# Will this change to a Trainium2 kernel pass its check?

The kernel runs 3 model parts in a row (tinystar, lstm, stablelm) on the 8 cores of one Trainium2 chip. It is written with Tile and Bass and kept as a source tree under src/, which a build step joins into one file. The check builds it, runs it in the instruction-level simulator with the race detector on, and compares the outputs with a reference. The source before the change passes.

## The change

~~~diff
--- a/src/common/norm.py
+++ b/src/common/norm.py
@@ -1,6 +1,7 @@
+from src.common import transpose
+from src.common.arena import Span
 from src.common.kit import ACT, ALU, BF16, F32
-from src.common.arena import Span
-P, STATS, AGGR = 128, 6, 2
+P, STATS = 128, 6
 def spans(prefix, width, first, last):
     return [
         Span(f"{prefix}_stats", [P, 8, STATS], F32, first, last),
@@ -18,12 +19,15 @@
     nc.gpsimd.tensor_tensor(out=mom[:, 2:3], in0=mom[:, 1:2], in1=k.consts.minus_half[:], op=ALU.pow)
     nc.vector.tensor_scalar(out=unit[:], in0=x, scalar1=mom[:, 0:1], scalar2=mom[:, 2:3], op0=ALU.subtract, op1=ALU.mult)
     return unit
-def gain_bias(k, out, ps, gain, bias, n, source=lambda i: i):
-    nc = k.nc
-    for i in range(n):
-        s = source(i)
+def turned(k, prefix, unit, out, gain, bias, blocks, spread=False):
+    nc, halves = k.nc, [k.arena.bank(f"{prefix}_norm", [P, blocks // 2, P], BF16, nth=n) for n in range(2)]
+    for i in range(blocks):
+        transpose.block(k, halves[i % 2][:, i // 2, :], unit, i, blocks if spread else 1)
+    for i in range(out.shape[1]):
+        src, g, b = halves[i % 2][:, i % blocks // 2, :], gain[:, i : i + 1], bias[:, i : i + 1]
         if i % 2:
-            nc.scalar.activation(out=out[:, i, :], in_=ps[:, s * P : (s + 1) * P], func=ACT.Identity, scale=gain[:, i : i + 1], bias=bias[:, i : i + 1])
-            continue
-        k.mark = nc.vector.tensor_scalar(out=out[:, i, :], in0=ps[:, s * P : (s + 1) * P], scalar1=gain[:, i : i + 1], scalar2=bias[:, i : i + 1], op0=ALU.mult, op1=ALU.add)
+            nc.scalar.activation(out=out[:, i, :], in_=src, func=ACT.Identity, scale=g, bias=b)
+        else:
+            nc.vector.tensor_scalar(out=out[:, i, :], in0=src, scalar1=g, scalar2=b, op0=ALU.mult, op1=ALU.add)
+    return out
 
--- a/src/common/transpose.py
+++ b/src/common/transpose.py
@@ -1,8 +1,8 @@
 P = 128
+def block(k, out, src, i, step=1):
+    view = src[:].rearrange("p (f n) -> p n f", n=step)[:, i, :] if step > 1 else src[:, i * P : (i + 1) * P]
+    k.nc.tensor.transpose(out, view, k.consts.ident[:])
 def blocks(k, out, src, n):
     for i in range(n):
-        k.nc.tensor.transpose(out[:, i * P : (i + 1) * P], src[:, i * P : (i + 1) * P], k.consts.ident[:])
-def spread_blocks(k, out, src, n):
-    for i in range(n):
-        k.nc.tensor.transpose(out[:, i * P : (i + 1) * P], src[:].rearrange("p (f n) -> p n f", n=n)[:, i, :], k.consts.ident[:])
+        block(k, out[:, i * P : (i + 1) * P], src, i)
 
--- a/src/schedule.py
+++ b/src/schedule.py
@@ -29,7 +29,10 @@
     with k.exchange.session({f"kv{i}": k.arena.tile(f"t_kv_all{i}")[:] for i in range(LAYERS)}):
         for layer in range(LAYERS):
             hT = t_qkv.normed(k, layer, 0, x_in if layer == 0 else None)
-            every = t_qkv.keys_values(k, layer, hT)
+            with by_hand(k, "PE"):
+                every = t_qkv.keys_values(k, layer, hT)
+                qz, out = t_qkv.queries(k, layer, hT)
+                warm.products(k, WARM_EXCHANGE, 1)
             if layer == 0:
                 t_load.mask(k)
                 t_load.blanks(k)
@@ -43,8 +46,6 @@
                 l_load.input_weight(k)
             else:
                 l_load.weights(k)
-            qz, out = t_qkv.queries(k, layer, hT)
-            warm.products(k, WARM_EXCHANGE, 1, out)
             keys, values = t_qkv.spread(k, every)
             mixT = attend.attend(k, qz, keys, values)
             out = t_project.attention_out(k, layer, mixT)
--- a/src/stablelm/plan.py
+++ b/src/stablelm/plan.py
@@ -3,7 +3,7 @@
 from src.common.kit import BF16, CORES, F32
 from src.stablelm.config import CHUNK, CHUNKS, HALF, HEAD, HI, K, LO, LOADS, OWN, OWN_WIDTH, P, PAST, ROT, SCORES, SEQS, TURNS
 PARAM_ROWS = 2 * K
-BANKS = {"s_params": (6,), "s_norm": (6,), "s_qkv": (4,), "s_qT": (6,), "s_scores": (7,), "s_soft": (4,), "s_pT": (7,), "s_new": (6,), "s_values": (4,), "s_out": (4,)}
+BANKS = {"s_params": (6,), "s_norm": (6, 7), "s_qkv": (4,), "s_qT": (6,), "s_scores": (7,), "s_soft": (4,), "s_pT": (7,), "s_new": (6,), "s_values": (4,), "s_out": (4,)}
 def spans():
     out = norm.spans("s", HALF, "l2", "l2") + params.spans("s", PARAM_ROWS, "hand", "hand", "l2")
     out += [
--- a/src/stablelm/qkv.py
+++ b/src/stablelm/qkv.py
@@ -1,15 +1,10 @@
-from src.common import norm, transpose
-from src.common.kit import BF16
+from src.common import norm
 from src.stablelm.config import EPS, HALF, K, KHALF, OWN_WIDTH, P
 CUTS = ((0, 512), (512, 3 * OWN_WIDTH))
 def normed(k):
-    a = k.arena
+    a, p = k.arena, k.params["s"]
     unit = norm.centre(k, "s", a.tile("s_x")[:].rearrange("p c f -> p (c f)"), HALF, EPS, 512)
-    ps = a.bank("s_norm", [P, HALF], BF16)
-    transpose.blocks(k, ps, unit, KHALF)
-    hT, p = a.tile("s_hT"), k.params["s"]
-    norm.gain_bias(k, hT, ps, p.col("g_a"), p.col("b_a"), K, lambda i: i % KHALF)
-    return hT
+    return norm.turned(k, "s", unit, a.tile("s_hT"), p.col("g_a"), p.col("b_a"), KHALF)
 def start(k):
     ps, bias = k.arena.bank("s_qkv", [P, 3 * OWN_WIDTH]), k.arena.tile("s_b_qkv")
     for lo, hi in CUTS:
--- a/src/tinystar/load.py
+++ b/src/tinystar/load.py
@@ -15,7 +15,8 @@
     x_in = a.tile("t_x_in")
     view = k.ins["tinystar_x"].rearrange("(i c j) d -> i c j d", i=BLOCKS, c=CORES)
     for i in range(BLOCKS):
-        nc.scalar.dma_start(out=x_in[RUN * i : RUN * (i + 1), :], in_=view[i, bass.ds(k.pid_act, 1), :, :].rearrange("c j d -> (c j) d"))
+        queue, pid = (nc.sync, k.pid) if i % 2 else (nc.scalar, k.pid_act)
+        queue.dma_start(out=x_in[RUN * i : RUN * (i + 1), :], in_=view[i, bass.ds(pid, 1), :, :].rearrange("c j d -> (c j) d"))
     nc.gpsimd.tensor_copy(a.tile("t_x")[:], x_in[:])
     return x_in
 def vectors(k):
--- a/src/tinystar/plan.py
+++ b/src/tinystar/plan.py
@@ -7,8 +7,8 @@
 FIRST, LAST, END = "t0.norm", "t1.down", "hand"
 PARAM_ROWS = LAYERS * KW + LAYERS * KH + LAYERS
 BANKS = {
-    "t_params": (7,), "t_norm": (7, 5), "t_q": (0,), "t_kv": (2,), "t_vT": (3,), "t_scores": tuple(range(6)), "t_small": (6, 7),
-    "t_out": (0,), "t_up": (0, 1, 2, 3), "t_rows": (6,), "t_y0": (5,), "warm": (4, 6, 7),
+    "t_params": (7,), "t_norm": (5, 4), "t_q": (0,), "t_kv": (2,), "t_vT": (3,), "t_scores": tuple(range(6)), "t_small": (6, 7),
+    "t_out": (0,), "t_up": (0, 1, 2, 3), "t_rows": (6,), "t_y0": (5,), "warm": (3, 6, 7),
 }
 def spans():
     a, z = "setup", LAST
--- a/src/tinystar/qkv.py
+++ b/src/tinystar/qkv.py
@@ -1,14 +1,10 @@
-from src.common import norm, transpose
+from src.common import norm
 from src.common.kit import ALU, BF16, F32
 from src.tinystar.config import BLOCKS, CHUNKS, EPS, HEAD, KW, NORM_CHUNK, P, RUN, WIDTH
 def normed(k, layer, which, x=None):
-    a = k.arena
+    a, cols = k.arena, k.arena.tile("t_norms")
     unit = norm.centre(k, "t", (x or a.tile("t_x"))[:], WIDTH, EPS, NORM_CHUNK)
-    ps = a.bank("t_norm", [P, WIDTH], BF16, nth=which)
-    transpose.spread_blocks(k, ps, unit, KW)
-    hT, cols = a.fresh("t_hT"), a.tile("t_norms")
-    norm.gain_bias(k, hT, ps, cols[:, 2 * which, layer], cols[:, 2 * which + 1, layer], KW)
-    return hT
+    return norm.turned(k, "t", unit, a.fresh("t_hT"), cols[:, 2 * which, layer], cols[:, 2 * which + 1, layer], KW, spread=True)
 def keys_values(k, layer, hT):
     nc, a = k.nc, k.arena
     w = k.stream.take(f"kv{layer}")
~~~

## Review

The change moves norm transposes to two banks, reorders queries and the warm products under by_hand, and alters bank maps. The diff alone does not show what surrounds the moved lines in src/schedule.py. What does the schedule run before and after the layer loop, and where does it use by_hand at present?

~~~text
$ cat -n src/schedule.py | sed -n '1,80p'
1	from src.common import consts, stream, warm
2	from src.common.arena import Arena
3	from src.common.exchange import Exchange
4	from src.common.order import by_hand
5	from src.common.stream import Stream
6	from src.lstm import load as l_load, plan as l_plan, project as l_project, start as l_start, step as l_step
7	from src.lstm.config import PAIR, PARTS, STEPS
8	from src.stablelm import inputs as s_inputs, load as s_load, plan as s_plan, project as s_project, qkv as s_qkv, rope, score, soft, value
9	from src.stablelm.config import CHUNKS, HELD, K as K_BLOCKS, LOADS, SCORES, TURNS, VALUES
10	from src.tinystar import attend, ffn, finish, load as t_load, plan as t_plan, project as t_project, qkv as t_qkv
11	from src.tinystar.config import LAYERS, P, RUN
12	STAGES = ["setup"] + [f"t{i}.{s}" for i in range(LAYERS) for s in ("norm", "qkv", "attend", "proj", "up", "down")]
13	STAGES += ["hand"] + [f"l{s}" for s in range(STEPS)] + ["end"]
14	def all_spans():
15	    return consts.spans("setup", "end") + warm.spans("setup", "l2") + stream.spans("setup", RING_LAST) + t_plan.spans() + l_plan.spans() + s_plan.spans()
16	RING_LAST = {i: "t1.proj" for i in range(2, 6)} | {i: "t1.up" for i in range(6, 12)} | {i: "t1.down" for i in (0, 1, 12, 13, 14, 15)}
17	WARM_NORM, WARM_EXCHANGE = 12, 12
18	def flat(tile, lead):
19	    names = " ".join("abc"[: len(tile.shape) - lead])
20	    return tile[:].rearrange(f"p r {names} -> p r ({names})") if len(tile.shape) > 3 else tile[:]
21	def tinystar(k, ahead):
22	    x_in = t_load.tokens(k)
23	    t_load.norms(k)
24	    t_load.weights(k, 0, "kv")
25	    k.stream.hold(x_in[P - RUN :])
26	    t_load.weights(k, 0, "q")
27	    t_load.weights(k, 0, "o")
28	    t_load.vectors(k)
29	    with k.exchange.session({f"kv{i}": k.arena.tile(f"t_kv_all{i}")[:] for i in range(LAYERS)}):
30	        for layer in range(LAYERS):
31	            hT = t_qkv.normed(k, layer, 0, x_in if layer == 0 else None)
32	            every = t_qkv.keys_values(k, layer, hT)
33	            if layer == 0:
34	                t_load.mask(k)
35	                t_load.blanks(k)
36	            k.stream.hold(every)
37	            for part in ("o", "up", "down")[layer == 0 :]:
38	                t_load.weights(k, layer, part)
39	            if layer == 0:
40	                for part in ("kv", "q"):
41	                    t_load.weights(k, 1, part)
42	                s_load.weights(k)
43	                l_load.input_weight(k)
44	            else:
45	                l_load.weights(k)
46	            qz, out = t_qkv.queries(k, layer, hT)
47	            warm.products(k, WARM_EXCHANGE, 1, out)
48	            keys, values = t_qkv.spread(k, every)
49	            mixT = attend.attend(k, qz, keys, values)
50	            out = t_project.attention_out(k, layer, mixT)
51	            warm.products(k, WARM_NORM, 0, out)
52	            hT = t_qkv.normed(k, layer, 1)
53	            ffn.mlp(k, layer, hT, WARM_NORM if layer + 1 < LAYERS else 0)
54	            if layer == 1:
55	                ahead.loads("down", None)
56	    return finish.rounded(k)
57	def lstm(k, y0, y0T, between):
58	    slots = {n: flat(k.arena.tile(f"l_xT{n[1]}"), 2) for n in ("x1", "x2")}
59	    slots |= {f"state{s}": k.arena.tile(f"l_state{s}")[:] for s in range(1, STEPS + 1)}
60	    slots |= {"x3": k.arena.tile("s_x")[:], "mixT": flat(k.arena.tile("s_mixT_all"), 2)}
61	    slots |= {"y0": finish.buffer(k), "y2": s_project.buffer(k)} | {f"y1{n}": l_project.buffer(k, n) for n in range(len(PARTS))}
62	    with k.exchange.session(slots), by_hand(k, "PE", "DVE", "ACT", "POOL"):
63	        l_start.inputs(k, y0T)
64	        warm.products(k, WARM_EXCHANGE, 2)
65	        twice = l_start.state(k)
66	        l_start.own_block(k)
67	        between.turns("hand")
68	        states, banks = [k.arena.tile("l_state0")[:]], l_step.input_parts(k, 0)
69	        for s in range(STEPS):
70	            if s == 2:
71	                l_project.step_rows(k, 1, states[2])
72	                s_inputs.gather(k)
73	            l_step.state_part(k, s, banks, states[s])
74	            mine, twice = l_step.cell(k, s, banks, twice)
75	            states.append(l_step.spread(k, s, mine))
76	            between.sends(s, y0)
77	            between.loads(s, slots["x3"] if s == HELD else None)
78	            if s not in (0, 2):
79	                l_project.step_rows(k, s - 1, states[s])
80	            between.first(s)
~~~

Those lines showed the layer loop and the lstm by_hand block over four engines; what runs after line 80 remains to be seen. What does the rest of src/schedule.py order around the stablelm norm and its banks?

~~~text
$ cat -n src/schedule.py | sed -n '80,159p'
80	            between.first(s)
81	            if s % PAIR == 1 and s + 1 < STEPS:
82	                banks = l_step.input_parts(k, s + 1)
83	            between.then(s)
84	            if s < 2:
85	                warm.products(k, WARM_EXCHANGE, 2)
86	        l_project.step_rows(k, STEPS - 1, states[STEPS])
87	        between.last()
88	class Between:
89	    def __init__(self, k):
90	        self.k, self.raw = k, {}
91	    def load(self, chunk):
92	        if chunk < CHUNKS:
93	            self.raw[chunk] = s_load.keys(self.k, chunk)
94	        else:
95	            s_load.values(self.k, chunk - CHUNKS)
96	    def turn(self, chunk):
97	        s_load.turn(self.k, chunk, self.raw.pop(chunk))
98	    def loads(self, s, arrived):
99	        if arrived is not None:
100	            self.k.stream.hold(arrived)
101	        for chunk in LOADS.get(s, ()):
102	            self.load(chunk)
103	    def turns(self, s):
104	        for chunk in TURNS.get(s, ()):
105	            self.turn(chunk)
106	    def sends(self, s, y0):
107	        if s == 3:
108	            finish.send(self.k, y0)
109	        if s == PARTS[0][1] + 1:
110	            l_project.send(self.k, 0)
111	        if s == PARTS[1][1] + 1:
112	            l_project.send(self.k, 1)
113	    def first(self, s):
114	        k = self.k
115	        if s == 2:
116	            warm.products(k, WARM_EXCHANGE, 2)
117	            hT, self.ps = s_qkv.normed(k), s_qkv.start(k)
118	            s_qkv.products(k, self.ps, hT, range(K_BLOCKS))
119	        if s == 5:
120	            self.values(s)
121	            self.mixT = value.mix(k, self.ps, self.new_ps)
122	    def then(self, s):
123	        k = self.k
124	        if s == 2:
125	            self.turns("qkv")
126	            self.qkv = s_qkv.rows(k, self.ps)
127	            rope.turn(k, self.qkv)
128	        if s == 3:
129	            self.qd, self.ps = score.columns(k, self.qkv), score.start(k)
130	            score.new_key(k, self.qkv)
131	        self.turns(s)
132	        if s in SCORES:
133	            score.past(k, self.ps, self.qd, range(*SCORES[s]))
134	        if s == 4:
135	            p = soft.softmax(k, score.stored(k, self.ps))
136	            self.new_ps = value.new_part(k, self.qkv)
137	            self.pd, self.ps = value.columns(k, p), value.start(k)
138	            self.values(s)
139	        if s == 5:
140	            s_load.out_weight(k)
141	            finish.store(k)
142	        if s == 6:
143	            l_project.store(k, 0)
144	        if s == 7:
145	            s_project.output(k, self.mixT)
146	    def values(self, s):
147	        value.past(self.k, self.ps, self.pd, range(*VALUES[s]))
148	    def last(self):
149	        k = self.k
150	        l_project.send(k, 2)
151	        s_project.store(k)
152	        l_project.store(k, 1)
153	        l_project.store(k, 2)
154	def run(tc, ctx, kit):
155	    k = kit
156	    k.arena = Arena(tc, ctx, all_spans(), STAGES, t_plan.BANKS | l_plan.BANKS | s_plan.BANKS)
157	    k.stream, k.exchange, k.params = Stream(k), Exchange(k), {}
158	    k.consts = consts.Consts(k)
159	    warm.clear(k)
~~~

Queries and keys_values now run in one by_hand block on PE. What do src/tinystar/qkv.py lines 1 to 49 issue on PE and on other engines?

~~~text
$ cat -n src/tinystar/qkv.py | sed -n '1,49p'
1	from src.common import norm, transpose
2	from src.common.kit import ALU, BF16, F32
3	from src.tinystar.config import BLOCKS, CHUNKS, EPS, HEAD, KW, NORM_CHUNK, P, RUN, WIDTH
4	def normed(k, layer, which, x=None):
5	    a = k.arena
6	    unit = norm.centre(k, "t", (x or a.tile("t_x"))[:], WIDTH, EPS, NORM_CHUNK)
7	    ps = a.bank("t_norm", [P, WIDTH], BF16, nth=which)
8	    transpose.spread_blocks(k, ps, unit, KW)
9	    hT, cols = a.fresh("t_hT"), a.tile("t_norms")
10	    norm.gain_bias(k, hT, ps, cols[:, 2 * which, layer], cols[:, 2 * which + 1, layer], KW)
11	    return hT
12	def keys_values(k, layer, hT):
13	    nc, a = k.nc, k.arena
14	    w = k.stream.take(f"kv{layer}")
15	    ps = a.bank("t_kv", [P, P])
16	    for i in range(KW):
17	        for n in range(2):
18	            nc.tensor.matmul(ps[n * HEAD : (n + 1) * HEAD, :], lhsT=w[:, n, i, :], rhs=hT[:, i, :], start=i == 0, stop=i == KW - 1)
19	    mine = a.fresh("t_kv")
20	    nc.vector.tensor_scalar(out=mine[:], in0=ps[:], scalar1=k.params["t"].col("b_kv", layer, 1), scalar2=None, op0=ALU.add)
21	    return k.exchange.gather(f"kv{layer}", mine[:])
22	def queries(k, layer, hT):
23	    nc, a = k.nc, k.arena
24	    w = [k.stream.take(f"q{layer}{half}") for half in range(2)]
25	    ps = a.bank("t_q", [P, KW, P])
26	    for n in range(KW):
27	        for i in range(KW):
28	            out = nc.tensor.matmul(ps[:, n, :], lhsT=w[i // 3][:, i % 3, n * P : (n + 1) * P], rhs=hT[:, i, :], start=i == 0, stop=i == KW - 1)
29	    qz, bias = a.tile("t_qz"), k.params["t"].col("b_q", layer * KW, KW)
30	    for h in range(2):
31	        rows = slice(h * HEAD, (h + 1) * HEAD)
32	        for lo, hi in ((0, 4), (4, KW)):
33	            spread = bias[rows, lo:hi].unsqueeze(2).to_broadcast([HEAD, hi - lo, P])
34	            nc.vector.tensor_tensor(out=qz[rows, lo:hi, h, :], in0=ps[rows, lo:hi, :], in1=spread, op=ALU.add)
35	    return qz, out
36	def spread(k, every):
37	    nc, a = k.nc, k.arena
38	    keys, vT, values = a.fresh("t_keys"), a.fresh("t_vT"), a.tile("t_values")
39	    order = lambda t: t.rearrange("p i c (r j) -> p i (c r) j", j=RUN)
40	    src = every.rearrange("p r (i j) -> p i r j", j=RUN)
41	    nc.vector.tensor_copy(order(keys[0:HEAD]), src[0:HEAD])
42	    nc.scalar.copy(out=order(keys[HEAD:P]), in_=src[0:HEAD])
43	    nc.gpsimd.tensor_copy(order(vT[HEAD:P]), src[HEAD:P])
44	    ps = a.bank("t_vT", [P, BLOCKS, CHUNKS, HEAD], BF16)
45	    for i in range(BLOCKS):
46	        for c in range(CHUNKS):
47	            nc.tensor.transpose(ps[:, i, c, :], vT[HEAD:P, i, c, :], k.consts.ident[HEAD:P, HEAD:P])
48	    nc.vector.tensor_copy(values[:, :, :, 0:HEAD], ps[:])
49	    return keys, values
~~~

Hazards: t_load.blanks now runs after queries writes t_qz; bank sharing of 3, 4, 5 and 7; PE order by hand. Which parts of t_qz do the blanks write?

~~~text
$ cat -n src/tinystar/load.py | sed -n '1,57p'
1	import numpy as np
2	import concourse.bass as bass
3	from src.common.kit import ALU, BF16, CORES, F32
4	from src.common.params import Params
5	from src.tinystar import peak
6	from src.tinystar.config import BLOCKS, CHUNKS, DOWN_ROWS, HEAD, HIDDEN, KH, KW, LAYERS, MASKED, P, RUN, UP_COLS, WIDTH
7	NORMS = ("g_a", "b_a", "g_m", "b_m")
8	def norms(k):
9	    raw, cols = k.arena.tile("t_norms_in"), k.arena.tile("t_norms")
10	    for i, name in enumerate(NORMS):
11	        k.nc.sync.dma_start(out=raw[:, i], in_=k.ins[f"tinystar_{name}"].rearrange("l (p k) -> p l k", p=P))
12	    k.nc.scalar.copy(out=cols[:], in_=raw[:])
13	def tokens(k):
14	    a, nc = k.arena, k.nc
15	    x_in = a.tile("t_x_in")
16	    view = k.ins["tinystar_x"].rearrange("(i c j) d -> i c j d", i=BLOCKS, c=CORES)
17	    for i in range(BLOCKS):
18	        nc.scalar.dma_start(out=x_in[RUN * i : RUN * (i + 1), :], in_=view[i, bass.ds(k.pid_act, 1), :, :].rearrange("c j d -> (c j) d"))
19	    nc.gpsimd.tensor_copy(a.tile("t_x")[:], x_in[:])
20	    return x_in
21	def vectors(k):
22	    rows = lambda name: k.ins[f"tinystar_{name}"].rearrange("l (n p) -> (l n) p", p=P)
23	    entries = [("b_q", LAYERS * KW, [(rows("b_q"), 0, 0)]), ("b_up", LAYERS * KH, [(rows("b_up"), 0, 0)])]
24	    entries += [("b_kv", LAYERS, [(k.ins["tinystar_b_k"], 0, 0), (k.ins["tinystar_b_v"], 0, HEAD)])]
25	    k.params["t"] = Params(k, "t", entries)
26	    bias = k.arena.tile("t_bias")
27	    for i, name in enumerate(("b_o", "b_down")):
28	        src = k.ins[f"tinystar_{name}"].rearrange("l d -> (l d)").unsqueeze(0)
29	        k.nc.sync.dma_start(out=bias[:, i * LAYERS * WIDTH : (i + 1) * LAYERS * WIDTH], in_=src)
30	def mask(k):
31	    a, nc = k.arena, k.nc
32	    table = nc.inline_tensor(np.repeat(RUN * np.arange(CORES), P).reshape(CORES, P).astype(np.float32), name="core_table")
33	    nc.sync.dma_start(out=a.tile("t_core")[:], in_=table[bass.ds(k.pid, 1), :].rearrange("o p -> p o"))
34	    order = a.tile("t_order")
35	    nc.gpsimd.iota(order[:], pattern=[[P, CHUNKS], [-1, RUN]], base=0, channel_multiplier=1, allow_small_or_imprecise_dtypes=True)
36	    nc.gpsimd.tensor_scalar(out=a.tile("t_mask")[:], in0=order[:], scalar1=a.tile("t_core")[:], scalar2=MASKED, op0=ALU.is_gt, op1=ALU.mult)
37	def blanks(k):
38	    k.nc.gpsimd.memset(k.arena.tile("t_qz")[:], 0.0)
39	    k.nc.gpsimd.memset(k.arena.tile("t_values")[:], 1.0)
40	    peak.constants(k)
41	def weights(k, layer, part):
42	    w = lambda name: k.ins[f"tinystar_w_{name}"][layer]
43	    by_k = lambda ap: ap.rearrange("(k p) n -> p k n", p=P)
44	    by_p = lambda ap: ap.rearrange("(p k) n -> p k n", p=P)
45	    s = k.stream
46	    if part == "kv":
47	        s.ring(f"kv{layer}", [P, 2, KW, HEAD], (0, by_p(w("k"))), (1, by_p(w("v"))))
48	    if part in ("q", "o"):
49	        view = (by_p if part == "q" else by_k)(w(part))
50	        for half in range(2):
51	            s.ring(f"{part}{layer}{half}", [P, KW // 2, WIDTH], (None, view[:, half * KW // 2 : (half + 1) * KW // 2, :]))
52	    if part == "up":
53	        for i in range(HIDDEN // UP_COLS):
54	            s.ring(f"up{layer}{i}", [P, KW, UP_COLS], (None, by_p(w("up"))[:, :, i * UP_COLS : (i + 1) * UP_COLS]))
55	    if part == "down":
56	        for i in range(KH // DOWN_ROWS):
57	            s.ring(f"down{layer}{i}", [P, DOWN_ROWS, WIDTH], (None, by_k(w("down"))[:, i * DOWN_ROWS : (i + 1) * DOWN_ROWS, :]))
~~~

blanks at src/tinystar/load.py line 38 clears the whole of t_qz, and the change puts it after queries. Banks 4 and 5 now hold both norm halves while t_scores spans banks 0 to 5 and warm takes bank 3. What does src/tinystar/attend.py allocate and read by hand?

~~~text
$ cat -n src/tinystar/attend.py | sed -n '1,37p'
1	from src.common.kit import ACT
2	from src.common.order import by_hand
3	from src.tinystar import grid, mix, peak
4	from src.tinystar.config import CHUNKS, PAIRS, RUN, SCALE
5	def scores(k, pair, qz, keys):
6	    nc, banks = k.nc, []
7	    for b, cols in enumerate(grid.COLS):
8	        ps = k.arena.bank("t_scores", [128, cols], nth=3 * pair + b)
9	        banks.append(ps)
10	        for n, i in enumerate(grid.BLOCKS_OF[b]):
11	            for c in range(CHUNKS):
12	                nc.tensor.matmul(grid.chunk(ps, i, c), lhsT=keys[:, i, c, :], rhs=qz[:, pair, :, RUN * i :], start=n == c == 0, stop=False)
13	        mask = k.arena.tile("t_mask")[:].unsqueeze(2).to_broadcast([128, CHUNKS, 2, RUN])
14	        for i in grid.BLOCKS_OF[b]:
15	            nc.tensor.matmul(grid.both(ps, i)[:, :, :, 0:RUN], lhsT=k.consts.ident[:], rhs=mask, start=False, stop=i == grid.BLOCKS_OF[b][-1])
16	    return banks
17	def exponentials(k, pair, banks):
18	    nc, p = k.nc, k.arena.fresh(f"t_p{pair % 2}")
19	    for ps, at, cols in zip(banks, grid.START, grid.COLS):
20	        nc.scalar.activation(out=p[:, at : at + cols], in_=ps[:], func=ACT.Exp, scale=SCALE)
21	    return p
22	def attend(k, qz, keys, values):
23	    mixT = k.arena.fresh("t_mixT")
24	    banks, tops, p, rows = {}, {}, {}, {}
25	    with by_hand(k, "PE", "DVE", "ACT", "POOL"):
26	        for it in range(PAIRS + 3):
27	            if it < PAIRS:
28	                banks[it] = scores(k, it, qz, keys)
29	                tops[it] = peak.over_keys(k, it, banks[it])
30	            if 0 <= it - 1 < PAIRS:
31	                peak.subtract(k, banks[it - 1], tops.pop(it - 1))
32	                p[it - 1] = exponentials(k, it - 1, banks.pop(it - 1))
33	            if 0 <= it - 2 < PAIRS:
34	                rows[it - 2] = mix.mix(k, it - 2, p.pop(it - 2), values)
35	            if 0 <= it - 3 < PAIRS:
36	                mix.turn(k, it - 3, rows.pop(it - 3), mixT)
37	    return mixT
~~~

The stablelm norm now also takes bank 7 during the lstm by_hand block. Which lstm tiles hold bank 7?

~~~text
$ grep -rnE 'BANKS|bank\(' src/lstm
src/lstm/step.py:2:from src.lstm.config import BANKS, F, G, I, K, O, P, PAIR, SEQS, SOURCE_K
src/lstm/step.py:6:    for b, gates in enumerate(BANKS):
src/lstm/step.py:7:        ps = a.bank("l_gates", [P, len(gates), PAIR * SEQS], nth=b)
src/lstm/step.py:22:    for ps, gates in zip(banks, BANKS):
src/lstm/step.py:28:    gate = {g: of_step(ps, s)[:, n, :] for ps, gates in zip(banks, BANKS) for n, g in enumerate(gates)}
src/lstm/config.py:10:BANKS = ((G, I), (F,), (O,))
src/lstm/start.py:25:    ps = a.bank("l_start", [P, K + 2, SEQS], BF16)
src/lstm/project.py:5:    ps = a.bank("l_rows", [SEQS, P])
src/lstm/plan.py:7:BANKS = {"l_gates": (0, 1, 2), "l_rows": (3,), "l_start": (7,)}
~~~

Whether a memset that follows a write of the same tile stays behind it depends on how Tile orders accesses. Which docs lines describe program order, manual_schedule and release of overlapping tiles?

~~~text
$ grep -rnE 'manual_schedule|program order|WAW|write after write|overlap|release' docs
(library or docs, not printed)
~~~

The docs grep pointed to docs/trainium-docs/programming-models/02-tile.md. How do first writes of overlapping tiles wait?

~~~text
$ cat -n docs/trainium-docs/programming-models/02-tile.md | sed -n '28,68p'
(library or docs, not printed)
~~~

Which lines of the Tile page describe manual_schedule, program order and cycles, so that a PE-only region can be judged?

~~~text
$ grep -rnE 'manual_schedule|scheduler|deadlock|cycle of|source order|program order' docs/trainium-docs/programming-models/02-tile.md
(library or docs, not printed)
~~~

The lstm grep gave l_start as the only lstm table entry on bank 7. What does src/lstm/start.py do with l_start, and is it read out before step 2, where s_norm takes bank 7?

~~~text
$ cat -n src/lstm/start.py | sed -n '1,37p'
1	import concourse.bass as bass
2	from src.common.kit import ALU, BF16, CORES
3	from src.lstm.config import G, GATES, K, P, SEQS, SKIP, SOURCE_K
4	from src.tinystar.config import BLOCK, RUN
5	def inputs(k, y0T):
6	    k.exchange.gather("x1", y0T[:, 1].rearrange("p k j -> p (k j)"), "R p f -> S p R f")
7	    k.exchange.gather("x2", y0T[:, 2:4].rearrange("p i k j -> p (i k j)"), "R p f -> S p R f")
8	def rows(k, i, first, count):
9	    a, out = k.arena, []
10	    while count:
11	        block, at = divmod(first, BLOCK)
12	        n = min(count, BLOCK - at)
13	        tile = a.tile("l_xT1")[:, :, i, :] if block == 0 else a.tile("l_xT2")[:, :, block - 1, i, :]
14	        out.append((tile[:, at // RUN : (at + n) // RUN, :], n))
15	        first, count = first + n, count - n
16	    return out
17	def own_block(k):
18	    a, mine = k.arena, bass.ds(k.nc.gpsimd.partition_id() % SOURCE_K, 1)
19	    own = a.tile("l_x_own")[:].rearrange("p (i c j) -> p i c j", c=CORES, j=RUN)
20	    k.nc.gpsimd.dma_start(out=own[:, 0], in_=a.tile("l_xT1")[:, :, mine, :].rearrange("p c k j -> p c (k j)"))
21	    for i in range(2):
22	        k.nc.gpsimd.dma_start(out=own[:, 1 + i], in_=a.tile("l_xT2")[:, :, i, mine, :].rearrange("p c k j -> p c (k j)"))
23	def state(k):
24	    a, nc = k.arena, k.nc
25	    ps = a.bank("l_start", [P, K + 2, SEQS], BF16)
26	    ident = k.consts.ident[:SEQS, :SEQS]
27	    nc.tensor.transpose(ps[:, K + 1, 0:GATES], a.tile("l_b_in")[:], k.consts.ident[:GATES, :GATES])
28	    bias = a.tile("l_bias")
29	    for g in range(GATES):
30	        nc.vector.tensor_scalar(out=bias[:, g : g + 1], in0=ps[:, K + 1, g : g + 1], scalar1=1.0 if g == G else 0.5, scalar2=None, op0=ALU.mult)
31	    for i in range(K):
32	        nc.tensor.transpose(ps[:, i, :], a.tile("l_h0")[:, i * P : (i + 1) * P], ident)
33	    nc.tensor.transpose(ps[:, K, :], a.tile("l_c0")[:], ident)
34	    nc.vector.tensor_copy(a.tile("l_state0")[:], ps[:, 0:K, :])
35	    cell = a.fresh("l_cell0")
36	    nc.vector.tensor_scalar(out=cell[:], in0=ps[:, K, :], scalar1=2.0, scalar2=None, op0=ALU.mult)
37	    return cell
~~~

start.py showed l_start read out before step 2. Line 48 of the Tile page, on tiles placed with an offset, ties a tile's first write to the last use of older tiles on the same bytes; line 110 keeps dependencies; line 184 has manual regions keep waits. How does reference.py scale layer 0 queries?

~~~text
$ cat -n reference.py | sed -n '1,80p'
1	"""3 layers in a row; each one after the first takes a block of the output before it, and every output is returned.
2	1. Two Tiny-StarCoder layers in a row on a 1024-token prompt.
3	2. One LSTM over 8 steps of 96 sequences (rows are step by step).
4	3. One StableLM-2-1.6B layer, one new token for each of 128 sequences with a cache of 128: the attention half.
5	"""
6	import jax
7	import jax.numpy as jnp
8	kernel_name = 'stack_tinystar_lstm_stablelm'
9	
10	def _draw(key, shape, scale, shift):
11	    return (shift + scale * jax.random.normal(key, shape, jnp.float32)).astype(jnp.bfloat16)
12	
13	def _angles(first, count, width, base):
14	    steps = base ** (-jnp.arange(0, width, 2, dtype=jnp.float32) / width)
15	    return jnp.arange(first, first + count, dtype=jnp.float32)[:, None] * steps[None, :]
16	
17	def setup_inputs():
18	    ks = jax.random.split(jax.random.key(0), 40)
19	    return {'tinystar_x': _draw(ks[0], (1024, 768), 1.0, 0.0), 'tinystar_g_a': _draw(ks[1], (2, 768), 0.1, 1.0), 'tinystar_b_a': _draw(ks[2], (2, 768), 0.1, 0.0), 'tinystar_w_q': _draw(ks[3], (2, 768, 768), 0.04691, 0.0), 'tinystar_b_q': _draw(ks[4], (2, 768), 0.1, 0.0), 'tinystar_w_k': _draw(ks[5], (2, 768, 64), 0.04691, 0.0), 'tinystar_b_k': _draw(ks[6], (2, 64), 0.1, 0.0), 'tinystar_w_v': _draw(ks[7], (2, 768, 64), 0.036084, 0.0), 'tinystar_b_v': _draw(ks[8], (2, 64), 0.1, 0.0), 'tinystar_w_o': _draw(ks[9], (2, 768, 768), 0.072169, 0.0), 'tinystar_b_o': _draw(ks[10], (2, 768), 0.1, 0.0), 'tinystar_g_m': _draw(ks[11], (2, 768), 0.1, 1.0), 'tinystar_b_m': _draw(ks[12], (2, 768), 0.1, 0.0), 'tinystar_w_up': _draw(ks[13], (2, 768, 3072), 0.036084, 0.0), 'tinystar_b_up': _draw(ks[14], (2, 3072), 0.1, 0.0), 'tinystar_w_down': _draw(ks[15], (2, 3072, 768), 0.018042, 0.0), 'tinystar_b_down
20	
21	def _ln(v, gain, bias, eps):
22	    c = v - jnp.mean(v, axis=-1, keepdims=True)
23	    return c * jax.lax.rsqrt(jnp.mean(c * c, axis=-1, keepdims=True) + eps) * gain + bias
24	
25	def _turn_stablelm(v, cos, sin):
26	    n = cos.shape[-1]
27	    lo, hi, rest = (v[..., :n].copy(), v[..., n:2 * n].copy(), v[..., 2 * n:].copy())
28	    return jnp.concatenate([lo * cos - hi * sin, hi * cos + lo * sin, rest], axis=-1)
29	
30	def _tinystar(x, g_a, b_a, w_q, b_q, w_k, b_k, w_v, b_v, w_o, b_o, g_m, b_m, w_up, b_up, w_down, b_down):
31	    x, g_a, b_a, w_q, b_q, w_k, b_k, w_v, b_v, w_o, b_o, g_m, b_m, w_up, b_up, w_down, b_down = (a.astype(jnp.float32) for a in (x, g_a, b_a, w_q, b_q, w_k, b_k, w_v, b_v, w_o, b_o, g_m, b_m, w_up, b_up, w_down, b_down))
32	    for i in range(2):
33	        h = _ln(x, g_a[i], b_a[i], 1e-05)
34	        q = (h @ w_q[i] + b_q[i]).reshape(1024, 1, 12, 64)
35	        k = (h @ w_k[i] + b_k[i]).reshape(1024, 1, 64)
36	        val = (h @ w_v[i] + b_v[i]).reshape(1024, 1, 64)
37	        s = jnp.einsum('tkge,rke->kgtr', q, k) * 0.125
38	        gap = jnp.arange(1024)[:, None] - jnp.arange(1024)[None, :]
39	        s = jnp.where(gap >= 0, s, -jnp.inf)
40	        mix = jnp.einsum('kgtr,rke->tkge', jax.nn.softmax(s, axis=-1), val).reshape(1024, 768)
41	        y = mix @ w_o[i] + b_o[i]
42	        x = x + y
43	        h = _ln(x, g_m[i], b_m[i], 1e-05)
44	        pre = h @ w_up[i] + b_up[i]
45	        hid = jax.nn.gelu(pre, approximate=True)
46	        y = hid @ w_down[i] + b_down[i]
47	        x = x + y
48	    return x.astype(jnp.bfloat16)
49	
50	def _lstm(x, w_in, b_in, w_back, h0, c0, w_o, b_o):
51	    x, w_in, b_in, w_back, h0, c0, w_o, b_o = (a.astype(jnp.float32) for a in (x, w_in, b_in, w_back, h0, c0, w_o, b_o))
52	    drive = (x @ w_in + b_in).reshape(8, 96, 4096)
53	    state, cell, trail = (h0, c0, [])
54	    for i in range(8):
55	        gates = drive[i] + state @ w_back
56	        cell = jax.nn.sigmoid(gates[:, 1024:2048]) * cell + jax.nn.sigmoid(gates[:, :1024]) * jnp.tanh(gates[:, 2048:3072])
57	        state = jax.nn.sigmoid(gates[:, 3072:]) * jnp.tanh(cell)
58	        trail.append(state)
59	    x = x + jnp.concatenate(trail) @ w_o + b_o
60	    return x.astype(jnp.bfloat16)
61	
62	def _stablelm(x, g_a, b_a, w_q, b_q, w_k, b_k, w_v, b_v, k_past, v_past, w_o, cos, sin):
63	    x, g_a, b_a, w_q, b_q, w_k, b_k, w_v, b_v, k_past, v_past, w_o, cos, sin = (a.astype(jnp.float32) for a in (x, g_a, b_a, w_q, b_q, w_k, b_k, w_v, b_v, k_past, v_past, w_o, cos, sin))
64	    h = _ln(x, g_a, b_a, 1e-06)
65	    q = (h @ w_q + b_q).reshape(128, 32, 1, 64)
66	    k = (h @ w_k + b_k).reshape(128, 32, 64)
67	    val = (h @ w_v + b_v).reshape(128, 32, 64)
68	    q = _turn_stablelm(q, cos[:, None, None, :], sin[:, None, None, :])
69	    k = _turn_stablelm(k, cos[:, None, :], sin[:, None, :])
70	    keys = jnp.concatenate([k_past, k[:, :, None, :]], axis=2)
71	    vals = jnp.concatenate([v_past, val[:, :, None, :]], axis=2)
72	    s = jnp.einsum('bkge,bkse->bkgs', q, keys) * 0.125
73	    mix = jnp.einsum('bkgs,bkse->bkge', jax.nn.softmax(s, axis=-1), vals).reshape(128, 2048)
74	    y = mix @ w_o
75	    x = x + y
76	    return x.astype(jnp.bfloat16)
77	
78	def reference(tinystar_x, tinystar_g_a, tinystar_b_a, tinystar_w_q, tinystar_b_q, tinystar_w_k, tinystar_b_k, tinystar_w_v, tinystar_b_v, tinystar_w_o, tinystar_b_o, tinystar_g_m, tinystar_b_m, tinystar_w_up, tinystar_b_up, tinystar_w_down, tinystar_b_down, lstm_w_in, lstm_b_in, lstm_w_back, lstm_h0, lstm_c0, lstm_w_o, lstm_b_o, stablelm_g_a, stablelm_b_a, stablelm_w_q, stablelm_b_q, stablelm_w_k, stablelm_b_k, stablelm_w_v, stablelm_b_v, stablelm_k_past, stablelm_v_past, stablelm_w_o, stablelm_cos, stablelm_sin):
79	    y0 = _tinystar(tinystar_x, tinystar_g_a, tinystar_b_a, tinystar_w_q, tinystar_b_q, tinystar_w_k, tinystar_b_k, tinystar_w_v, tinystar_b_v, tinystar_w_o, tinystar_b_o, tinystar_g_m, tinystar_b_m, tinystar_w_up, tinystar_b_up, tinystar_w_down, tinystar_b_down)
80	    y1 = _lstm(jnp.concatenate([y0[256:, :], y0[256:, :256]], axis=1), lstm_w_in, lstm_b_in, lstm_w_back, lstm_h0, lstm_c0, lstm_w_o, lstm_b_o)
~~~

The zeroed t_qz matters just where it is read or written. Which lines in all of src/ name t_qz or the variable qz, and is there a later writer in layer 0?

~~~text
$ grep -rnE 'qz|blanks|t_values' src
src/tinystar/plan.py:26:        Span("t_qz", [P, KW, 2, P], BF16, a, z),
src/tinystar/plan.py:30:        Span("t_values", [P, BLOCKS, CHUNKS, SUMMED], BF16, a, z),
src/tinystar/attend.py:5:def scores(k, pair, qz, keys):
src/tinystar/attend.py:12:                nc.tensor.matmul(grid.chunk(ps, i, c), lhsT=keys[:, i, c, :], rhs=qz[:, pair, :, RUN * i :], start=n == c == 0, stop=False)
src/tinystar/attend.py:22:def attend(k, qz, keys, values):
src/tinystar/attend.py:28:                banks[it] = scores(k, it, qz, keys)
src/tinystar/load.py:37:def blanks(k):
src/tinystar/load.py:38:    k.nc.gpsimd.memset(k.arena.tile("t_qz")[:], 0.0)
src/tinystar/load.py:39:    k.nc.gpsimd.memset(k.arena.tile("t_values")[:], 1.0)
src/tinystar/qkv.py:29:    qz, bias = a.tile("t_qz"), k.params["t"].col("b_q", layer * KW, KW)
src/tinystar/qkv.py:34:            nc.vector.tensor_tensor(out=qz[rows, lo:hi, h, :], in0=ps[rows, lo:hi, :], in1=spread, op=ALU.add)
src/tinystar/qkv.py:35:    return qz, out
src/tinystar/qkv.py:38:    keys, vT, values = a.fresh("t_keys"), a.fresh("t_vT"), a.tile("t_values")
src/schedule.py:35:                t_load.blanks(k)
src/schedule.py:46:            qz, out = t_qkv.queries(k, layer, hT)
src/schedule.py:49:            mixT = attend.attend(k, qz, keys, values)
~~~

The t_qz grep over the whole of src/ showed two writers, src/tinystar/load.py line 38 and src/tinystar/qkv.py line 34, so in layer 0 nothing puts the query values back into t_qz between the moved blanks and attend. The tolerance was not seen. Does the check report wrong outputs from layer 0 attention without queries, or does it stop earlier?

## Verdict

1. The change moves queries ahead of mask and blanks in src/schedule.py, moves norm halves to two banks, drops the argument out from one warm.products call, and splits the x_in loads.
2. Before, blanks cleared t_qz (src/tinystar/load.py line 38, GpSimd memset of the whole tile) and queries then wrote the per-head halves (src/tinystar/qkv.py line 34, Vector). Now the memset is traced after those writes. Tile keeps dependencies, so the second write likely waits for the first; no race arises, but layer 0 queries become zero. No other line of src/ writes t_qz.
3. attend.py line 12 multiplies keys by that zero tile, so scores hold the mask alone and softmax is uniform over allowed keys. reference.py line 34 has real queries; the drawn weights (0.04691 over 768 inputs) give scores of order one, so y0 likely leaves the tolerance, which was not seen.
4. Banks: t_norm on 5 and 4, and warm on 3, share with t_scores, t_up and t_vT; line 48 of the Tile page, on tiles placed with an offset, has a tile's first write wait for the last use of older tiles on the same bytes. s_norm on 7 follows l_start, read out in start.py lines 30 to 36, and precedes s_scores at step 3.
5. For the by_hand region, line 184 of the Tile page has manual regions keep waits; no cycle was found in the lines read. peak.constants was not opened and stays open, with low weight.

Forecast: wrong values.

## The check

~~~text
tile_stack_tinystar_lstm_stablelm.py: 40 modules, 1295 lines
Relative error of output 0 in the simulator: 3.765e-01
Relative error of output 1 in the simulator: 3.091e-01
Relative error of output 2 in the simulator: 3.863e-01
E   AssertionError: relative error 3.764519e-01 > 2e-2 in output 0
E   assert 0.37645186249121626 < 0.02
1 failed
~~~

## Finding the cause

The check named output 0 with relative error 3.76e-01 against 2e-2, as a zeroed layer 0 t_qz would give; the exact lines of the changed schedule are needed. Where do blanks and queries now stand in src/schedule.py?

~~~text
$ cat -n src/schedule.py | sed -n '28,58p'
28	    t_load.vectors(k)
29	    with k.exchange.session({f"kv{i}": k.arena.tile(f"t_kv_all{i}")[:] for i in range(LAYERS)}):
30	        for layer in range(LAYERS):
31	            hT = t_qkv.normed(k, layer, 0, x_in if layer == 0 else None)
32	            with by_hand(k, "PE"):
33	                every = t_qkv.keys_values(k, layer, hT)
34	                qz, out = t_qkv.queries(k, layer, hT)
35	                warm.products(k, WARM_EXCHANGE, 1)
36	            if layer == 0:
37	                t_load.mask(k)
38	                t_load.blanks(k)
39	            k.stream.hold(every)
40	            for part in ("o", "up", "down")[layer == 0 :]:
41	                t_load.weights(k, layer, part)
42	            if layer == 0:
43	                for part in ("kv", "q"):
44	                    t_load.weights(k, 1, part)
45	                s_load.weights(k)
46	                l_load.input_weight(k)
47	            else:
48	                l_load.weights(k)
49	            keys, values = t_qkv.spread(k, every)
50	            mixT = attend.attend(k, qz, keys, values)
51	            out = t_project.attention_out(k, layer, mixT)
52	            warm.products(k, WARM_NORM, 0, out)
53	            hT = t_qkv.normed(k, layer, 1)
54	            ffn.mlp(k, layer, hT, WARM_NORM if layer + 1 < LAYERS else 0)
55	            if layer == 1:
56	                ahead.loads("down", None)
57	    return finish.rounded(k)
58	def lstm(k, y0, y0T, between):
~~~

blanks also calls peak.constants, which was left open. Which engines and tiles does src/tinystar/peak.py use in constants, so that blanks can move ahead of queries inside a PE region without new order on PE?

~~~text
$ cat -n src/tinystar/peak.py | sed -n '1,41p'
1	from src.common.arena import Span
2	from src.common.kit import ALU, AX, BF16
3	from src.tinystar import grid
4	from src.tinystar.config import BLOCKS, CHUNKS, MASKED, P, RUN
5	RUNS = 2 * BLOCKS
6	SLOTS = BLOCKS * CHUNKS
7	def spans(first, last):
8	    out = [Span("t_minus", [P, P], BF16, "setup", last)]
9	    for i in range(2):
10	        out += [
11	            Span(f"t_slots{i}", [P, SLOTS, RUNS], BF16, "setup", last),
12	            Span(f"t_top{i}", [P, RUNS], BF16, first, last),
13	            Span(f"t_fold{i}", [P, RUNS], BF16, first, last),
14	            Span(f"t_spread{i}", [P, RUNS, RUN], BF16, "setup", last),
15	        ]
16	    return out
17	def constants(k):
18	    k.nc.vector.memset(k.arena.tile("t_minus")[:], -1.0)
19	    for i in range(2):
20	        k.nc.gpsimd.memset(k.arena.tile(f"t_slots{i}")[:], MASKED)
21	        k.nc.gpsimd.memset(k.arena.tile(f"t_spread{i}")[:], 0.0)
22	def over_keys(k, pair, banks):
23	    nc, a, n = k.nc, k.arena, pair % 2
24	    slots, spread, (top, fold) = a.tile(f"t_slots{n}"), a.tile(f"t_spread{n}"), (a.fresh(f"t_{x}{n}") for x in ("top", "fold"))
25	    for b, ps in enumerate(banks):
26	        for i in grid.BLOCKS_OF[b]:
27	            out = slots[:, CHUNKS * i : CHUNKS * (i + 1), :].rearrange("p c (h t) -> p c h t", h=2)[:, :, :, i:]
28	            nc.vector.tensor_reduce(out=out, in_=grid.both(ps, i).rearrange("p c h (t x) -> p c h t x", x=RUN), axis=AX.X, op=ALU.max, apply_transpose=True)
29	    nc.vector.tensor_reduce(out=top[:], in_=slots[:].rearrange("p s r -> p r s"), axis=AX.X, op=ALU.max)
30	    for half in (64, 32):
31	        src = top if half == 64 else fold
32	        nc.vector.tensor_tensor(out=fold[0:half, :], in0=src[0:half, :], in1=src[half : 2 * half, :], op=ALU.max)
33	    ident = k.consts.ident[0:RUN, 0:RUN].unsqueeze(1).to_broadcast([RUN, RUNS, RUN])
34	    nc.vector.tensor_tensor(out=spread[0:RUN], in0=fold[0:RUN, :].unsqueeze(2).to_broadcast([RUN, RUNS, RUN]), in1=ident, op=ALU.mult)
35	    return spread
36	def subtract(k, banks, spread):
37	    cols = spread[:].rearrange("r (h b) x -> r h (b x)", h=2)
38	    for b, ps in enumerate(banks):
39	        for i in grid.BLOCKS_OF[b]:
40	            rhs = cols[:, :, RUN * i :].unsqueeze(1).to_broadcast([P, CHUNKS, 2, grid.tokens(i)])
41	            k.nc.tensor.matmul(grid.both(ps, i), lhsT=k.arena.tile("t_minus")[:], rhs=rhs, start=False, stop=False, skip_group_check=True)
~~~

Lines 34 and 38 of src/schedule.py show queries before blanks, and src/tinystar/peak.py lines 17 to 21 show constants using Vector and GpSimd memsets, with no PE instruction. Does the check pass when mask and blanks stand between keys_values and queries?

The check names output 0 with relative error 3.76e-01 against 2e-2; outputs 1 and 2 also show large errors, and they are fed from y0. In layer 0 the changed src/schedule.py traces t_qkv.queries at line 34, which fills both head halves of t_qz (src/tinystar/qkv.py line 34), and then t_load.blanks at line 38, whose first memset (src/tinystar/load.py line 38) clears all of t_qz to zero. src/tinystar/attend.py line 12 then reads zero queries, so layer 0 attends uniformly over the allowed keys. Layer 1 has no blanks and is not cleared. The moved line 34, placed ahead of the layer 0 branch, set it off. In the old order the memset was traced before the query writes.

~~~diff
--- a/src/schedule.py
+++ b/src/schedule.py
@@ -31,11 +31,11 @@
             hT = t_qkv.normed(k, layer, 0, x_in if layer == 0 else None)
             with by_hand(k, "PE"):
                 every = t_qkv.keys_values(k, layer, hT)
+                if layer == 0:
+                    t_load.mask(k)
+                    t_load.blanks(k)
                 qz, out = t_qkv.queries(k, layer, hT)
                 warm.products(k, WARM_EXCHANGE, 1)
-            if layer == 0:
-                t_load.mask(k)
-                t_load.blanks(k)
             k.stream.hold(every)
             for part in ("o", "up", "down")[layer == 0 :]:
                 t_load.weights(k, layer, part)
~~~

The check likely passes: t_qz is cleared first and then filled by queries in layer 0, so the three relative errors should fall below 2e-2. The PE order of keys_values, queries and warm products stays as the change wrote it, since mask and blanks hold no PE instruction in the lines read.

~~~text
tile_stack_tinystar_lstm_stablelm.py: 40 modules, 1295 lines
Relative error of output 0 in the simulator: 4.514e-03
Relative error of output 1 in the simulator: 4.790e-03
Relative error of output 2 in the simulator: 5.901e-03
1 passed
~~~

The fix was run again with one part left out at a time (lines of the changed kernel):
- src/schedule.py:34: needed; without it: E   AssertionError: Releasing unallocated Tile BassTileRelease(name='I-4792', opcode='TileRelease', engine=EngineType.SP, debug=OpDebugInfo(op_name=None, tensorizer_id=None, filename='
- src/schedule.py:36: needed; without it: E   ValueError: Tensor name 'core_table' already used (TensorDebugInfo(tensor_name='core_table', format='NC', shape=VecI64([8, 128])))

## Why

In layer 0 the changed src/schedule.py called t_qkv.queries before t_load.blanks. queries writes the two head halves of t_qz (src/tinystar/qkv.py line 34), and blanks then clears the whole tile with a GpSimd memset (src/tinystar/load.py line 38), so src/tinystar/attend.py line 12 multiplied the keys by zeros. That run ended with relative error 3.76e-01 in output 0, against a limit of 2e-2. With mask and blanks placed ahead of queries, the check passed, with 4.514e-03 in output 0. The runs do not isolate the memset of t_qz: mask and the other memsets in blanks moved with it, and both runs with a part left out stopped on other errors. In these runs, the check passed where layer 0 cleared t_qz before the query writes in the source, and failed where it cleared t_qz after them.

Read before the verdict: src/schedule.py:1-80, src/schedule.py:80-159, src/tinystar/qkv.py:1-49, src/tinystar/load.py:1-57, src/tinystar/attend.py:1-37, docs/trainium-docs/programming-models/02-tile.md:28-68, src/lstm/start.py:1-37, reference.py:1-80.
